# Will this change to a Trainium2 kernel pass its check?

The kernel runs 3 model parts in a row (tinystar, lstm, stablelm) on the 8 cores of one Trainium2 chip. It is written with Tile and Bass and kept as a source tree under src/, which a build step joins into one file. The check builds it, runs it in the instruction-level simulator with the race detector on, and compares the outputs with a reference. The source before the change passes.

## The change

~~~diff
--- a/src/duet.py
+++ b/src/duet.py
@@ -83,15 +83,18 @@
     def turned_mix(self, half):
         return lambda s: self.decode.turn(s, half)
     def ahead(self):
-        return {0: {FORGET: (self.warm(3),)}, 2: {FORGET: (self.own_rows(1),), IN: (self.first_rows(1),)}, 5: {FORGET: (self.weigh(1),)},
+        return {0: {FORGET: (self.warm(3),)}, 1: {IN: (self.release,)}, 2: {FORGET: (self.own_rows(1),), IN: (self.first_rows(1),)}, 5: {FORGET: (self.weigh(1),)},
                 7: {FORGET: (self.taken(1),), CELL: (self.total(0), self.total(1)), OUT: (self.turned_mix(0), self.turned_mix(1))}}
+    def release(self, s):
+        s.early(s.act, self.ls.xsend)
+        s.hand(s.act, self.ls.xsend)
     def turned(self, s):
         heads.turned(s, self.arena, self.c, self.sl)
     def pieces(self):
         low, high, y0, y1 = (0, 1), (2, 3), list(self.outputs.y0.values()), self.outputs.y1
         return (
-            (self.second_drive, self.pump(2), self.warm(4), self.turn(9)),
-            (self.own_inputs(0), self.pump(2), self.drive(1, low + high), self.own_rows(0), self.first_rows(0), self.drive(2, low), self.decode.prepare,
+            (self.second_drive, self.pump(2), self.drive(1, low), self.warm(2), self.turn(9)),
+            (self.own_inputs(0), self.pump(2), self.drive(1, high), self.own_rows(0), self.first_rows(0), self.drive(2, low), self.decode.prepare,
              self.turn(3), self.stored(y0[0])),
             (self.pump(3), self.drive(2, high), self.drive(3, low + high), self.warm(4, 7), self.own_inputs(1), self.fold(1), self.own_inputs(2)),
             (self.pump(2), self.turned, self.fold(2), self.qkv(0), self.qkv(1), self.rotate, self.stored(y0[1])),
@@ -109,17 +112,15 @@
         store = lambda *ns: [lambda: out.store_tokens(*ns)]
         mixes = [lambda h=h: self.exchange.gather(sl.mixall[h][:].rearrange("p r u b -> p r (u b)"), sl.mixt[h][:].rearrange("p u b -> p (u b)"))
                  for h in range(2)]
-        ahead = {2: [lambda: self.exchange.gather(sl.x[:], ls.first[:])], 7: mixes}
-        inputs = lambda i: [lambda: start.send_inputs(ls, self.exchange, i)]
-        behind = (inputs(1) + first(0), inputs(2) + first(1) + store(0), [], first(2) + store(1), first(3, 0), first(4) + store(2, 3), first(5) + store(4),
-                  self.rows_sent(1) + store(5) + [lambda i=i: out.store_rows(i, act=True) for i in range(2)])
+        ahead = {1: [lambda: start.send_inputs(ls, self.exchange, 2)], 2: [lambda: self.exchange.gather(sl.x[:], ls.first[:])], 7: mixes}
+        behind = (first(0), first(1) + store(0), [], first(2) + store(1), first(3, 0), first(4) + store(2, 3), first(5) + store(4),
+                  store(5) + [lambda: out.store_rows(0, act=True)])
         return [(ahead.get(n, []), b) for n, b in enumerate(behind)]
-    def rows_sent(self, *pairs):
-        return [lambda: self.exchange.to_first(*(self.outputs.rows(self.ls, i) for i in pairs))]
     def run(self, outputs):
         self.outputs = outputs
         lanes, arena, c, ls, sl, ahead = self.lanes, self.arena, self.c, self.ls, self.sl, self.ahead()
-        start.send_inputs(ls, self.exchange, 0)
+        for i in range(2):
+            start.send_inputs(ls, self.exchange, i)
         with Section(lanes, "start_state") as s:
             start.start_state(s, arena, c, ls)
             for n in (1, 2):
@@ -137,10 +138,11 @@
             output.run(lanes, arena, sl, half)
         with Section(lanes, "rows") as s:
             self.own_rows(7)(s)
-        rows = [outputs.rows(ls, *at) for at in ((2,), (3, 0), (3, 1))]
+        rows = [outputs.rows(ls, *at) for at in ((1,), (2,), (3, 0), (3, 1))]
         last = [(sl.y2all[half][part], sl.y2[half][part], lambda r, half=half, part=part: sl.y2all[half][part, r, :], range(8))
                 for half, part in enumerate((slice(0, 64), slice(64, 128)))]
-        self.exchange.to_first(*rows[:2], *last, rows[2], settle=ls.y0[:])
+        self.exchange.to_first(*rows[:3], *last, rows[3], settle=ls.y0[:])
+        outputs.store_rows(1, act=True)
         for at in ((2,), (3, 0), (3, 1)):
             outputs.store_rows(*at)
         for half in range(2):
--- a/src/lstm/config.py
+++ b/src/lstm/config.py
@@ -3,7 +3,7 @@
 FT = 6
 FIRST_I, PER = 32, 12
 IN, FORGET, CELL, OUT = range(4)
-AHEAD = (2, 4, 2)
+AHEAD = (2, 2, 4)
 def sent(n):
     i = 0
     while n >= AHEAD[i]:
~~~

## Review

The change moves gathers of inputs, adds a release piece in the IN quarter of step 1 and sets AHEAD to (2, 2, 4). What do the functions around the schedule in src/duet.py look like before the change?

~~~text
$ cat -n src/duet.py | sed -n '1,80p'
1	from src.common import norm
2	from src.common.order import Section
3	from src.common.types import Act
4	from src.common.warm import warm
5	from src.lstm import cell, project, start, steps
6	from src.lstm.config import CELL, FORGET, IN, OUT
7	from src.stablelm import attend, heads, load, output
8	class Early:
9	    def __init__(self, lanes, arena, c, ls, sl, keys, ins, vectors):
10	        self.arena, self.c, self.ls, self.sl, self.keys, self.ins, self.lane = arena, c, ls, sl, keys, ins, vectors
11	    def vectors(self, s):
12	        load.small(s, self.ins, self.sl, self.lane)
13	    def columns(self, s):
14	        load.columns(s, self.arena, self.c, self.sl, 4)
15	    def hidden(self, s):
16	        self.keys.turn(s, 20)
17	    def wait(self, s):
18	        heads.shift(s, self.arena, self.c, self.sl, 0, 4)
19	        heads.fold(s, self.sl, 0)
20	    def hand_over(self, s, ready):
21	        start.turned(s, self.arena, self.c, self.ls, ready)
22	class Duet:
23	    def __init__(self, lanes, arena, c, ls, sl, keys, stream, exchange):
24	        self.lanes, self.arena, self.c, self.ls, self.sl, self.stream, self.exchange = lanes, arena, c, ls, sl, stream, exchange
25	        self.keys, self.decode, self.own = keys, attend.Decode(lanes.nc, arena, c, sl), lanes.dma()
26	    def turn(self, n):
27	        return lambda s: self.keys.turn(s, n)
28	    def pump(self, n, behind=False):
29	        def piece(s):
30	            if behind:
31	                s.sp.wait(s.dve, s.dve.n)
32	            self.stream.pump(s, n, 2)
33	        return piece
34	    def drive(self, i, quarters, step=(0, 1)):
35	        return lambda s: cell.drive(s, self.arena, self.ls, i, quarters, step)
36	    def second_drive(self, s):
37	        self.drive(0, range(4), (1,))(s)
38	    def fold(self, n):
39	        return lambda s: heads.fold(s, self.sl, n)
40	    def warm(self, n, bank=5):
41	        def piece(s):
42	            warm(s, self.arena, bank, self.c.ident[:], self.ls.w_back[:, 0, :], n)
43	            s.done(s.pe, self.c.ident)
44	        return piece
45	    def stored(self, *tensors):
46	        return lambda s: s.hold(s.dve, s.stated + 1, *tensors)
47	    def own_inputs(self, i):
48	        return lambda s: project.own_columns(s, self.c, self.ls, s.dve, i)
49	    def own_rows(self, *steps):
50	        def piece(s):
51	            for i, n in enumerate(steps):
52	                project.rows(s, self.arena, self.c, self.ls, n, 7 - i % 2, s.dve if i % 2 else s.act)
53	        return piece
54	    def first_rows(self, n):
55	        return lambda s: project.first_rows(s, self.arena, self.ls, n, 6)
56	    def own_columns(self, s):
57	        load.own_input(s, self.c, self.sl, self.own)
58	    def qkv(self, part):
59	        return lambda s: heads.project(s, self.arena, self.c, self.sl, part)
60	    def rotate(self, s):
61	        heads.rotate(s, self.sl)
62	    def queries(self, s):
63	        heads.spread(s, self.arena, self.c, self.sl, self.decode)
64	    def new_scores(self, s):
65	        heads.new_scores(s, self.arena, self.sl)
66	    def scores(self, g):
67	        return lambda s: self.decode.scores(s, g)
68	    def rows(self, *groups):
69	        return lambda s: self.decode.rows(s, *groups)
70	    def weigh(self, g):
71	        return lambda s: self.decode.weigh(s, g)
72	    def spread(self, g):
73	        return lambda s: self.decode.spread(s, g)
74	    def mixed(self, g):
75	        return lambda s: self.decode.mix(s, g)
76	    def taken(self, half):
77	        def piece(s):
78	            self.decode.take(s, 2 * half)
79	            self.decode.take(s, 2 * half + 1)
80	        return piece
~~~

Lines 1 to 80 showed the pieces of Duet, among them drive, own_inputs and first_rows, but not yet the schedule. How do pieces, sends and run put them in order, and where does each gather stand?

~~~text
$ cat -n src/duet.py | sed -n '80,155p'
80	        return piece
81	    def total(self, half):
82	        return lambda s: self.decode.total(s, half)
83	    def turned_mix(self, half):
84	        return lambda s: self.decode.turn(s, half)
85	    def ahead(self):
86	        return {0: {FORGET: (self.warm(3),)}, 2: {FORGET: (self.own_rows(1),), IN: (self.first_rows(1),)}, 5: {FORGET: (self.weigh(1),)},
87	                7: {FORGET: (self.taken(1),), CELL: (self.total(0), self.total(1)), OUT: (self.turned_mix(0), self.turned_mix(1))}}
88	    def turned(self, s):
89	        heads.turned(s, self.arena, self.c, self.sl)
90	    def pieces(self):
91	        low, high, y0, y1 = (0, 1), (2, 3), list(self.outputs.y0.values()), self.outputs.y1
92	        return (
93	            (self.second_drive, self.pump(2), self.warm(4), self.turn(9)),
94	            (self.own_inputs(0), self.pump(2), self.drive(1, low + high), self.own_rows(0), self.first_rows(0), self.drive(2, low), self.decode.prepare,
95	             self.turn(3), self.stored(y0[0])),
96	            (self.pump(3), self.drive(2, high), self.drive(3, low + high), self.warm(4, 7), self.own_inputs(1), self.fold(1), self.own_inputs(2)),
97	            (self.pump(2), self.turned, self.fold(2), self.qkv(0), self.qkv(1), self.rotate, self.stored(y0[1])),
98	            (self.own_columns, self.pump(2), self.queries, self.scores(0), self.pump(1), self.rows(0), self.new_scores, self.scores(1), self.weigh(0),
99	             self.rows(1)),
100	            (self.pump(2), self.scores(2), self.scores(3), self.rows(2), self.spread(0), self.rows(3), self.weigh(2), self.qkv(2), self.mixed(0), self.weigh(3),
101	             self.spread(1), self.stored(*y0[2:4])),
102	            (self.pump(3), self.mixed(1), self.spread(2), self.own_rows(3), self.spread(3), self.mixed(2), self.taken(0), self.decode.new_share, self.mixed(3),
103	             self.stored(y0[4])),
104	            (self.own_rows(2, 4, 5, 6), self.stored(y0[5], y1[0])),
105	        )
106	    def sends(self):
107	        ls, sl, out = self.ls, self.sl, self.outputs
108	        first = lambda n, *rows: [lambda: self.exchange.to_first(*(out.rows(ls, i) for i in rows), kept=[out.tokens(ls, n)])]
109	        store = lambda *ns: [lambda: out.store_tokens(*ns)]
110	        mixes = [lambda h=h: self.exchange.gather(sl.mixall[h][:].rearrange("p r u b -> p r (u b)"), sl.mixt[h][:].rearrange("p u b -> p (u b)"))
111	                 for h in range(2)]
112	        ahead = {2: [lambda: self.exchange.gather(sl.x[:], ls.first[:])], 7: mixes}
113	        inputs = lambda i: [lambda: start.send_inputs(ls, self.exchange, i)]
114	        behind = (inputs(1) + first(0), inputs(2) + first(1) + store(0), [], first(2) + store(1), first(3, 0), first(4) + store(2, 3), first(5) + store(4),
115	                  self.rows_sent(1) + store(5) + [lambda i=i: out.store_rows(i, act=True) for i in range(2)])
116	        return [(ahead.get(n, []), b) for n, b in enumerate(behind)]
117	    def rows_sent(self, *pairs):
118	        return [lambda: self.exchange.to_first(*(self.outputs.rows(self.ls, i) for i in pairs))]
119	    def run(self, outputs):
120	        self.outputs = outputs
121	        lanes, arena, c, ls, sl, ahead = self.lanes, self.arena, self.c, self.ls, self.sl, self.ahead()
122	        start.send_inputs(ls, self.exchange, 0)
123	        with Section(lanes, "start_state") as s:
124	            start.start_state(s, arena, c, ls)
125	            for n in (1, 2):
126	                heads.shift(s, arena, c, sl, n, 1 + n)
127	            c.table(s, Act.Exp)
128	        for n, (pieces, sends) in enumerate(zip(self.pieces(), self.sends())):
129	            steps.run(lanes, arena, c, ls, n, self.stream, self.exchange, pieces, sends, ahead.get(n, {}))
130	            if n == 2:
131	                with Section(lanes, "statistics") as s:
132	                    heads.statistics(s, sl)
133	                norm.power(lanes, c, sl, self.exchange.cc.last_trigger)
134	                with Section(lanes, "centre") as s:
135	                    heads.centre(s, sl)
136	        for half in range(2):
137	            output.run(lanes, arena, sl, half)
138	        with Section(lanes, "rows") as s:
139	            self.own_rows(7)(s)
140	        rows = [outputs.rows(ls, *at) for at in ((2,), (3, 0), (3, 1))]
141	        last = [(sl.y2all[half][part], sl.y2[half][part], lambda r, half=half, part=part: sl.y2all[half][part, r, :], range(8))
142	                for half, part in enumerate((slice(0, 64), slice(64, 128)))]
143	        self.exchange.to_first(*rows[:2], *last, rows[2], settle=ls.y0[:])
144	        for at in ((2,), (3, 0), (3, 1)):
145	            outputs.store_rows(*at)
146	        for half in range(2):
147	            outputs.store_last(sl.y2all[half], half)
~~~

Where in src/ are AHEAD, sent, xt, xsend, rows_sent, send_inputs and drive used?

~~~text
$ grep -rnE 'AHEAD|sent\(|\bxt\b|xsend|rows_sent|send_inputs|\.drive\(|\bsent\b|\.first\b|\.release|\.early\(|def early' src
src/duet.py:35:        return lambda s: cell.drive(s, self.arena, self.ls, i, quarters, step)
src/duet.py:37:        self.drive(0, range(4), (1,))(s)
src/duet.py:94:            (self.own_inputs(0), self.pump(2), self.drive(1, low + high), self.own_rows(0), self.first_rows(0), self.drive(2, low), self.decode.prepare,
src/duet.py:96:            (self.pump(3), self.drive(2, high), self.drive(3, low + high), self.warm(4, 7), self.own_inputs(1), self.fold(1), self.own_inputs(2)),
src/duet.py:112:        ahead = {2: [lambda: self.exchange.gather(sl.x[:], ls.first[:])], 7: mixes}
src/duet.py:113:        inputs = lambda i: [lambda: start.send_inputs(ls, self.exchange, i)]
src/duet.py:115:                  self.rows_sent(1) + store(5) + [lambda i=i: out.store_rows(i, act=True) for i in range(2)])
src/duet.py:117:    def rows_sent(self, *pairs):
src/duet.py:122:        start.send_inputs(ls, self.exchange, 0)
src/schedule.py:9:from src.lstm.config import AHEAD, STEPS
src/schedule.py:17:SENDS = 2 + 2 * 2 + len(AHEAD) + STEPS + 6 + 1 + STEPS // 2 + 1 + 2 + 2 + 1
src/schedule.py:42:        tinystar_load.first(s, ins, c, ts, lanes.dma())
src/schedule.py:47:    buffers = [*(t[:] for t in (*ts.kvall, *ts.htx, ts.partx, *ls.xt, *ls.state, sl.x, *sl.mixall, *sl.y2all)), *outputs.buffers()]
src/common/stream.py:34:        self.loads, self.sent = [], 0
src/common/stream.py:41:        for load in self.loads[self.sent:self.sent + n]:
src/common/stream.py:42:            lane = self.rings[self.sent % RING]
src/common/stream.py:52:            self.sent += 1
src/common/order.py:52:        self.early(self.sp, *tensors)
src/common/order.py:53:    def early(self, lane, *tensors):
src/lstm/config.py:6:AHEAD = (2, 4, 2)
src/lstm/config.py:7:def sent(n):
src/lstm/config.py:9:    while n >= AHEAD[i]:
src/lstm/config.py:10:        n, i = n - AHEAD[i], i + 1
src/lstm/start.py:4:from src.lstm.config import AHEAD, FIRST_I, KT, PER, SEQS
src/lstm/start.py:6:    out = p.xsend[:].rearrange("p s f b -> p f s b")
src/lstm/start.py:13:        s.hand(lane, p.xsend)
src/lstm/start.py:18:def send_inputs(p, exchange, i):
src/lstm/start.py:19:    first, n = sum(AHEAD[:i]), AHEAD[i]
src/lstm/start.py:20:    exchange.gather(p.xt[i][:], p.xsend[:, first:first + n].rearrange("p n f b -> p (n f b)"))
src/lstm/project.py:5:from src.lstm.config import FT, KT, PER, SEQS, sent
src/lstm/project.py:9:    src = p.xt[i][:].rearrange("p r (n f b) -> p n f r b", f=FT, b=PER)[:, :, bass.ds(c.pid % FT, 1)]
src/lstm/project.py:14:    s.done(lane, p.xt[i])
src/lstm/project.py:23:    i, at = sent(n)
src/lstm/project.py:40:    out = p.first[part, :]
src/lstm/project.py:46:    s.hand(s.dve, p.first)
src/lstm/cell.py:2:from src.lstm.config import CELL, FORGET, FT, IN, KT, OUT, SEQS, sent
src/lstm/cell.py:24:    s.done(s.pe, p.w_in, *(p.xt[sent(2 * i + t)[0]] for t in steps), arena.pairs[PAIR[i]])
src/lstm/plan.py:3:from src.lstm.config import AHEAD, FT, HID, KT, PER, SEQS, STEPS, sent
src/lstm/plan.py:6:        i, at = sent(n)
src/lstm/plan.py:7:        return self.xt[i][:].rearrange("p r (n f b) -> p n f r b", f=FT, b=PER)[:, at, k]
(49 lines in all)
~~~

config.sent maps a step to a part and an offset by AHEAD, and send_inputs gathers xt[i] from the xsend columns of that part. How does steps.run place ahead sends, behind sends, pieces and the hooks of ahead()?

~~~text
$ cat -n src/lstm/steps.py | sed -n '1,80p'
1	from src.common.order import Section
2	from src.lstm import cell
3	def run(lanes, arena, c, p, n, stream, exchange, pieces, sends, ahead):
4	    i, t = divmod(n, 2)
5	    with Section(lanes, f"step{n}") as s:
6	        s.early(s.pe, arena.pairs[cell.PAIR[i]])
7	        s.early(s.act, p.gate, p.prod, arena.pairs[cell.PAIR[i]])
8	        s.early(s.dve, p.gate, p.prod, *p.cell, p.send[t])
9	        state = p.state[n - 1] if n else p.h0t
10	        if n == 0:
11	            for q in cell.ORDER:
12	                cell.back(s, arena, p, 0, 0, q, state)
13	        def add(q):
14	            for piece in ahead.get(q, ()):
15	                piece(s)
16	            if n == 0:
17	                cell.drive(s, arena, p, 0, (q,), (0,))
18	                return s.pe.n
19	            return s.pe.mark(cell.back(s, arena, p, i, t, q, state))
20	        cell.advance(s, arena, p, i, t, add)
21	        s.give(p.w_back.name, s.pe)
22	        s.done(s.pe, p.w_back, state, arena.pairs[cell.PAIR[i]])
23	        s.stated = s.dve.n - 1
24	        stream.behind(s, s.dve, s.stated)
25	        for piece in pieces:
26	            piece(s)
27	    for send in sends[0]:
28	        send()
29	    exchange.gather(p.state[n][:], p.send[t][:])
30	    for send in sends[1]:
31	        send()
~~~

sends[0] runs after the step's section closes, at lines 27-28 of src/lstm/steps.py. What do cell.drive, cell.fold and the gate functions in src/lstm/cell.py read, and in which PSUM banks do they write?

~~~text
$ cat -n src/lstm/cell.py | sed -n '1,80p'
1	from src.common.types import P, Act, Alu
2	from src.lstm.config import CELL, FORGET, FT, IN, KT, OUT, SEQS, sent
3	PAIR = (0, 1, 0, 2)
4	ORDER = (FORGET, IN, CELL, OUT)
5	def gate(arena, i, t, q):
6	    bank = t if q in (FORGET, CELL) else 1 - t
7	    return arena.bank(2 * PAIR[i] + bank)[:, q * SEQS:(q + 1) * SEQS]
8	def inner(q):
9	    return 1.0 if q == CELL else 0.5
10	def fold(s, p):
11	    both = p.w_in[:, 0:2, :]
12	    s.dve.mark(s.lanes.nc.vector.tensor_tensor(both, both, p.w_in[:, FT:KT, :], Alu.add))
13	    s.hand(s.dve, p.w_in)
14	def drive(s, arena, p, i, quarters, steps=(0, 1)):
15	    nc = s.lanes.nc
16	    s.claim(s.pe, ("gates", PAIR[i]))
17	    for q in quarters:
18	        for t in steps:
19	            out = gate(arena, i, t, q)
20	            for k in range(FT):
21	                last = nc.tensor.matmul(out, lhsT=p.w_in[:, k, q * P:(q + 1) * P], rhs=p.inputs(2 * i + t, k), start=i > 0 and q == IN and k == 0,
22	                                        stop=False, skip_group_check=True)
23	    s.pe.mark(last)
24	    s.done(s.pe, p.w_in, *(p.xt[sent(2 * i + t)[0]] for t in steps), arena.pairs[PAIR[i]])
25	def back(s, arena, p, i, t, q, state):
26	    for k in range(KT):
27	        last = s.lanes.nc.tensor.matmul(gate(arena, i, t, q), lhsT=p.w_back[:, k, q * P:(q + 1) * P], rhs=state[:, k, :],
28	                                        start=i + t == 0 and q in (FORGET, IN) and k == 0, stop=k == KT - 1, skip_group_check=True)
29	    return last
30	def advance(s, arena, p, i, t, add):
31	    nc = s.lanes.nc
32	    old, new = p.cell[t], p.cell[1 - t]
33	    over = {CELL: FORGET, OUT: IN}
34	    read = {}
35	    for q in ORDER:
36	        if q in over:
37	            s.pe.wait(s.act, read[over[q]])
38	        s.act.wait(s.pe, add(q))
39	        read[q] = s.act.mark(nc.scalar.activation(p.gate[:, q, :], gate(arena, i, t, q), Act.Tanh, bias=p.b_gate[:, q:q + 1], scale=inner(q)))
40	        if q == IN:
41	            s.dve.wait(s.act, read[FORGET])
42	            s.dve.mark(nc.vector.scalar_tensor_tensor(p.prod[:, 1, :], p.gate[:, FORGET, :], 1.0, old[:], Alu.add, Alu.mult))
43	        if q == CELL:
44	            s.dve.wait(s.act, read[q])
45	            s.dve.mark(nc.vector.scalar_tensor_tensor(p.prod[:, 0, :], p.gate[:, IN, :], 1.0, p.gate[:, q, :], Alu.add, Alu.mult))
46	            s.dve.wait_self()
47	            summed = s.dve.mark(nc.vector.tensor_tensor(p.prod[:, 1, :], p.prod[:, 0, :], p.prod[:, 1, :], Alu.add))
48	    s.give(("gates", PAIR[i]), s.act)
49	    s.done(s.act, arena.pairs[PAIR[i]])
50	    s.act.wait(s.dve, summed)
51	    n = s.act.mark(nc.scalar.activation(p.prod[:, 0, :], p.prod[:, 1, :], Act.Tanh, scale=0.5))
52	    s.dve.wait(s.act, read[OUT])
53	    s.dve.mark(nc.vector.tensor_scalar(p.gate[:, OUT, :], p.gate[:, OUT, :], 0.5, 0.5, Alu.mult, Alu.add))
54	    s.dve.wait_self()
55	    s.dve.mark(nc.vector.tensor_scalar(new[:], p.prod[:, 1, :], 0.5, None, Alu.mult))
56	    s.dve.wait(s.act, n)
57	    s.hand(s.act, p.gate, p.prod)
58	    s.done(s.act, p.b_gate)
59	    s.dve.mark(nc.vector.tensor_tensor(p.send[t][:], p.gate[:, OUT, :], p.prod[:, 0, :], Alu.mult))
60	    s.hand(s.dve, p.send[t])
61	    s.dve.mark(nc.vector.engine_nop())
62	    s.hand(s.dve, p.gate, p.prod, *p.cell)
~~~

With AHEAD (2, 2, 4), sent(4) is (2, 0), so drive(2, low) in step 1 reads xt[2]. The schedule lists xt among the buffers at line 47 of src/schedule.py. What is done with those buffers?

~~~text
$ cat -n src/schedule.py | sed -n '1,80p'
1	from src.common.arena import Arena
2	from src.common.consts import Consts
3	from src.common.exchange import Exchange
4	from src.common.order import Lanes
5	from src.common.stream import RING, Stream
6	from src.duet import Duet, Early
7	from src.outputs import Outputs
8	from src.lstm import load as lstm_load
9	from src.lstm.config import AHEAD, STEPS
10	from src.lstm.plan import Plan as LstmPlan
11	from src.stablelm import load as stablelm_load
12	from src.stablelm.keys import Keys
13	from src.stablelm.plan import Plan as StablelmPlan
14	from src.tinystar import layers as tinystar
15	from src.tinystar import load as tinystar_load
16	from src.tinystar.plan import Plan as TinystarPlan
17	SENDS = 2 + 2 * 2 + len(AHEAD) + STEPS + 6 + 1 + STEPS // 2 + 1 + 2 + 2 + 1
18	DMAS = RING + 5
19	def all_loads(ins, c, ts, ls, sl):
20	    first, second = tinystar_load.loads(ins, ts, 0), tinystar_load.loads(ins, ts, 1)
21	    keys = stablelm_load.cache(sl.raw, ins["stablelm_k_past"])
22	    values = stablelm_load.cache(sl.values, ins["stablelm_v_past"])
23	    w_q, w_k, w_v, w_o = stablelm_load.weights(ins, sl)
24	    slots = ts.slots.tensors
25	    for i, load in enumerate(values[12:]):
26	        load.over(sl.keys[i])
27	    for i, slot in ((0, 1), (2, 2), (4, 3), (6, 4)):
28	        for load in values[i:i + 2]:
29	            load.over(slots[slot])
30	    w_back, w_in, h0a, h0b, c0, b_in, b_out, w_own = lstm_load.loads(ins, c, ls)
31	    for slot, loads in ((0, w_q), (5, w_k), (6, (c0, *w_v))):
32	        for load in loads:
33	            load.over(slots[slot])
34	    return [*first, *second[:3], w_back, w_in, h0a, h0b, b_in, b_out, w_own, *second[3:], c0, *w_k, *keys[:12], *w_q, *keys[12:15], *w_v,
35	            *values[:2], keys[15], *values[2:], *w_o]
36	def run(tc, ins, outs):
37	    nc = tc.nc
38	    arena, lanes = Arena(nc), Lanes(tc, DMAS)
39	    ts, ls, sl = TinystarPlan(arena), LstmPlan(arena), StablelmPlan(arena)
40	    stream = Stream(lanes)
41	    def first(s, c):
42	        tinystar_load.first(s, ins, c, ts, lanes.dma())
43	    c = Consts(lanes, arena, first, (*ts.rows, ls.b_out, sl.bias))
44	    outputs = Outputs(nc, outs, c.pid)
45	    stream.add(all_loads(ins, c, ts, ls, sl))
46	    keys, vectors = Keys(sl), [lanes.dma() for _ in range(2)]
47	    buffers = [*(t[:] for t in (*ts.kvall, *ts.htx, ts.partx, *ls.xt, *ls.state, sl.x, *sl.mixall, *sl.y2all)), *outputs.buffers()]
48	    with Exchange(tc, SENDS, buffers) as exchange:
49	        tinystar.run(lanes, arena, c, ts, stream, exchange, ins, vectors, ls.y0, Early(lanes, arena, c, ls, sl, keys, ins, vectors[1]))
50	        Duet(lanes, arena, c, ls, sl, keys, stream, exchange).run(outputs)
~~~

The inputs(n, k) function in src/lstm/plan.py picks xt by sent(n). How are xt, xsend and the other tiles of the LSTM placed there?

~~~text
$ cat -n src/lstm/plan.py | sed -n '1,70p'
1	from src.common.types import BF16, F32, P
2	from src.common.norm import STATS
3	from src.lstm.config import AHEAD, FT, HID, KT, PER, SEQS, STEPS, sent
4	class Plan:
5	    def inputs(self, n, k):
6	        i, at = sent(n)
7	        return self.xt[i][:].rearrange("p r (n f b) -> p n f r b", f=FT, b=PER)[:, at, k]
8	    def __init__(self, arena):
9	        early = arena.region("act", skip=3072)
10	        self.xt = [early.take(f"ls_xt{i}", [P, 8, n * FT * PER], BF16) for i, n in enumerate(AHEAD)]
11	        act = arena.region("act", skip=12 * 1024)
12	        self.state = [act.take(f"ls_state{i}", [P, KT, SEQS], BF16) for i in range(STEPS)]
13	        h0t = act.at
14	        self.h0t = act.take("ls_h0t", [P, KT, SEQS], BF16)
15	        at = h0t
16	        self.xown = []
17	        for i, n in enumerate(AHEAD):
18	            self.xown.append(arena.place(f"ls_xown{i}", [P, n, SEQS], BF16, at))
19	            at += n * SEQS * 2
20	        act = arena.region("act", skip=36 * 1024)
21	        self.send = [act.take(f"ls_send{i}", [P, SEQS], BF16) for i in range(2)]
22	        self.cell = [act.take(f"ls_cell{i}", [P, SEQS], F32) for i in range(2)]
23	        self.gate = act.take("ls_gate", [P, 4, SEQS], F32)
24	        self.prod = act.take("ls_prod", [P, 2, SEQS], F32)
25	        self.xsend = act.take("ls_xsend", [P, STEPS, FT, PER], BF16)
26	        self.y1 = [act.take(f"ls_y1{i}", [SEQS, 2, P], BF16) for i in range(3)] + [act.take(f"ls_y13{i}", [SEQS, 1, P], BF16) for i in range(2)]
27	        self.y0 = arena.region("act", skip=46080).take("y0", [P, FT * P], BF16)
28	        const = arena.region("const", skip=11 * 1024)
29	        self.w_own = const.take("ls_w_own", [P, KT, P], BF16)
30	        self.b_out = const.take("ls_b_out", [P, P], BF16)
31	        self.b_in = const.take("ls_b_in", [4, P], BF16)
32	        self.b_gate = const.take("ls_b_gate", [P, 4], F32)
33	        self.natural = const.take("ls_natural", [SEQS, SEQS], BF16)
34	        raw = arena.region("raw")
35	        self.w_in = raw.take("ls_w_in", [P, KT, 4 * P], BF16)
36	        self.w_back = raw.take("ls_w_back", [P, KT, 4 * P], BF16)
37	        keys = arena.region("keys", skip=60 * 1024 + P)
38	        self.h0 = [keys.take(f"ls_h0{i}", [SEQS, HID // 2], BF16) for i in range(2)]
39	        late = arena.region("ring", skip=62 * 1024)
40	        self.c0 = late.take("ls_c0", [SEQS, P], BF16)
41	        self.first = late.take("ls_first", [P, P // 2 + STATS], F32)
42	    def rows(self, n):
43	        return (self.y1[n // 2], n % 2) if n < STEPS - 2 else (self.y1[n - 3], 0)
~~~

plan.py places xt[0], xt[1], xt[2] from 3072 bytes into act, 8*6*12*2 = 1152 bytes a step, so the new parts begin at 3072, 5376 and 7680. All are shared_outs of the collective. What does gather in src/common/exchange.py wait for and trigger?

~~~text
$ cat -n src/common/exchange.py | sed -n '1,60p'
1	from concourse import mybir
2	from concourse.replica_groups import get_cc_xor_peer_info
3	from src.common.types import CORES, GROUPS
4	NODE = 128
5	class Exchange:
6	    def __init__(self, tc, sems, buffers):
7	        self.tc, self.used = tc, 0
8	        self.open = tc.collective(replica_groups=GROUPS, shared_outs=buffers, sems=sems)
9	    def __enter__(self):
10	        self.cc = self.open.__enter__()
11	        self.own = self.cc.sems[-1]
12	        return self
13	    def __exit__(self, *args):
14	        if args[0] is None:
15	            assert self.used + 1 == len(self.cc.sems), f"{self.used} sends"
16	        return self.open.__exit__(*args)
17	    def gather(self, every, mine, pattern="R p f -> S p R f", hold=False):
18	        sem = self.cc.sems[self.used]
19	        self.used += 1
20	        inc = self.cc.remote_dma_broadcast_einops(every, mine, remote_sem=sem, repeat=pattern)
21	        self.cc.wait_inc(sem, inc, acquire=[every], block_collective=hold)
22	    def to_peer(self, other, mine):
23	        sem = self.cc.sems[self.used]
24	        self.used += 1
25	        for arm in self.tc.SwitchCoreId([mybir.EngineType.Pool], n=NODE):
26	            peer = get_cc_xor_peer_info(arm.logical, 2)
27	            self.cc.remote_dma(other, mine, remote_sem=sem, pid=peer.peer_pid, routing_id=peer.peer_routing_id, dma_engine_mask=peer.peer_dma_mask)
28	        self.cc.wait_inc(sem, get_cc_xor_peer_info(0, 2).peer_dma_mask.bit_count(), acquire=[other])
29	    def to_first(self, *sends, kept=(), settle=None):
30	        sends = (*kept, *sends)
31	        sems = self.cc.sems[self.used:self.used + len(sends)]
32	        self.used += len(sends)
33	        peers = [get_cc_xor_peer_info(r, r) for r in range(CORES)]
34	        for arm in self.tc.SwitchCoreId([mybir.EngineType.Pool], n=NODE):
35	            r = arm.logical % CORES
36	            peer = get_cc_xor_peer_info(arm.logical, r)
37	            for sem, (every, mine, slot, cores) in zip(sems, sends):
38	                if r in cores:
39	                    own = self.own if any(mine is other[1] for other in kept) else None
40	                    self.cc.remote_dma(slot(r), mine, remote_sem=sem, pid=peer.peer_pid, routing_id=peer.peer_routing_id,
41	                                       dma_engine_mask=peer.peer_dma_mask, local_sem=own)
42	                if r == 0:
43	                    self.cc.wait_inc(sem, sum(peers[q].peer_dma_mask.bit_count() for q in cores), acquire=[every])
44	            if settle is not None:
45	                self.cc.wait_inc(self.own, peer.peer_dma_mask.bit_count(), acquire_for_writing=[settle], block_collective=True)
~~~

gather issues a broadcast and a wait_inc that acquires the landing tensor. Where does lib refuse or report a read of a tile that has no writer?

~~~text
$ grep -rnE 'uninitiali[sz]ed|never written|unwritten|before (it|they) (is|are|was) written|no writer|stale tile|read[- ]before[- ]write' lib/concourse
(library or docs, not printed)
~~~

The simulator's stub, bass_interp_rust.pyi 453 to 463, describes a check, on by default, that a read finds bytes last written through the tensor it reads. Whether a landing tensor counts as written by the trigger or by the marker is still open. Where is wait_inc defined in lib/concourse/tile.py, with acquire?

~~~text
$ grep -rnE 'def wait_inc|def _sent|overwritten|before (it|they) sends|write-after-read|WAR' lib/concourse/tile.py
(library or docs, not printed)
~~~

lib/concourse/tile.py line 727 defines wait_inc. Does wait_inc with acquire bind just the readers that follow it?

~~~text
$ cat -n lib/concourse/tile.py | sed -n '727,800p'
(library or docs, not printed)
~~~

A buffer named in acquire= is held for the arrivals in whatever this core reads from it or writes to it afterwards; a read ahead of the wait_inc is not among these. xt[2] in the new layout lies at 7680 to 12288 bytes of act. Which tinystar tensors lie there, by src/tinystar/plan.py, so that the bytes read before the gather are known?

~~~text
$ cat -n src/tinystar/plan.py | sed -n '1,40p'
1	from src.common.stream import Slots
2	from src.common.types import BF16, F32, P
3	from src.tinystar.config import B_Q, D, E, G_M, GROUPS, JT, KT, LAYERS, UT, VECTORS
4	class Plan:
5	    def __init__(self, arena):
6	        act = arena.region("act")
7	        self.x = [act.take(f"ts_x{name}", [P, D], BF16) for name in ("h", "l")]
8	        self.kvall = [act.take("ts_kvall0", [P, 8, P], BF16)]
9	        wkv = [act.at]
10	        self.wkv = [act.take("ts_wkv0", [P, KT, P], BF16)]
11	        act = arena.region("act", skip=12 * 1024)
12	        self.kvall.append(act.take("ts_kvall1", [P, 8, P], BF16))
13	        wkv.append(act.at)
14	        self.wkv.append(act.take("ts_wkv1", [P, KT, P], BF16))
15	        self.xn = act.take("ts_xn", [P, D], BF16)
16	        self.ht = act.take("ts_ht", [P, KT, P], BF16)
17	        self.qt = act.take("ts_qt", [P, GROUPS, 512], BF16)
18	        self.kt = act.take("ts_kt", [P, JT, P], BF16)
19	        self.kv = act.take("ts_kv", [P, P], BF16)
20	        self.vrow = act.take("ts_vrow", [P, JT, P], BF16)
21	        self.vt = act.take("ts_vt", [P, JT, E + 2], BF16)
22	        self.st = act.take("ts_st", [P, 2, 6], F32)
23	        self.mv = act.take("ts_mv", [P, 2], F32)
24	        self.rstd = act.take("ts_rstd", [P, 1], F32)
25	        self.top = act.take("ts_top", [P, 12], BF16)
26	        pt = act.at
27	        self.pt = [act.take(f"ts_pt{i}", [P, 512], BF16) for i in range(4)]
28	        self.htx = [arena.place(f"ts_htx{l}", [P, KT, P], BF16, at) for l, at in enumerate(wkv)]
29	        self.part, self.partx = (arena.place(f"ts_{name}", [P, D], BF16, pt + at) for name, at in (("part", 0), ("partx", 2048)))
30	        self.inv = act.take("ts_inv", [P, 4], F32)
31	        self.quotient = act.take("ts_quotient", [P, 4, E], BF16)
32	        self.mix = act.take("ts_mix", [P, KT, P], BF16)
33	        self.x32 = act.take("ts_x32", [P, D], F32)
34	        self.hid = act.take("ts_hid", [P, 2, UT, P], BF16)
35	        self.tokens = arena.region("act", skip=37 * 1024).take("ts_tokens", [P, D], BF16)
36	        const = arena.region("const", skip=2048)
37	        self.mask = const.take("ts_mask", [P, 2 * P], BF16)
38	        late = arena.region("act", skip=43904)
39	        assert act.at <= late.at
40	        self.maskt = late.take("ts_maskt", [P, 2, P], BF16)
~~~

ts_kvall0 starts at 3072 (2*768*2 if D is 768, likely) and ts_wkv0 follows it at 5120, so ts_wkv0 likely ends at 6656, below xt[2] at 7680. The read of xt[2] in step 1 stands ahead of its gather, and no wait covers it. A read of bytes without a writer weighs most, a race with the arrival less. What does the check report?

## Verdict

1. AHEAD becomes (2, 2, 4). By config.sent, steps 4 and 5 move from xt[1] to xt[2], places 0 and 1.
2. Step 1 keeps drive(2, low). cell.drive reads inputs(4) and inputs(5), thus xt[2] (plan.py 5-7).
3. Before, that read met xt[1], gathered behind step 0. Now send_inputs(2) is in ahead[1], and steps.py 27-28 issue it after the section of step 1 has closed. wait_inc's acquire holds later accesses of xt[2] for the arrivals, and the PE read stands ahead of it, so that read has no wait for the arrival.
4. release hands xsend on Act in step 1. It concerns the source of the send and does not protect xt[2].
5. xt[2] starts at 3072 + 4*1152 = 7680 in act. The tinystar tensors in front of 12 KB likely end at 6656 (D = 768), so the bytes are likely unwritten. With its default check on, the simulator raises if a matmul such as drive's reads SBUF bytes that are unwritten or were last written through another tensor.
6. drive(1, low) in step 0 reads xt[1], now gathered ahead of start_state, so that read is covered. warm takes bank 5; other writers of pair 1 between the halves were not all read.
7. Open: xt[1] over ts_wkv0 and ts_htx0 with the earlier send, and the later rows sends. Open too: whether arrivals could reach xt[2] before the read, which would make it a data race. The trigger follows the section in order, so the bad read weighs most.

Forecast: bad read.

## The check

~~~text
tile_stack_tinystar_lstm_stablelm.py: 35 modules, 1838 lines
E   concourse.bass_interp.WorkerFailure: Worker process crashed during simulation: 1 (exit code 1), 2 (exit code 1), 3 (exit code 1), 4 (exit code 1), 5 (exit code 1), 6 (exit code 1), 7 (exit code 1), 8 (exit code 1)
E   Worker 1 raised RuntimeError: Attempt to read data for sbuf tensor timed_kernel/ls_xt2_146 (id: 59) accessed memory that's uninitialized [len(self.mem_ids) = 195]
E   caused by RuntimeError: in instruction I-3310: OpDebugInfo(OpDebugInfoData { op_name: None, tensorizer_id: None, filename: Some("tile_stack_tinystar_lstm_stablelm.py"), lineno: Some(360), bass_funcname: Some("lstm_cell__drive"), kernel_name: Some("test_tile_stack_tinystar_lstm_stablelm:timed_kernel"), 
E   (The other workers' errors are in this exception's `raised`, and on stderr.)
1 failed
~~~

## Finding the cause

The check names ls_xt2, read uninitialised by lstm_cell__drive, which confirms the read in step 1. What do rows, store_rows and buffers in src/outputs.py read?

~~~text
$ cat -n src/outputs.py | sed -n '1,75p'
1	from src.common.types import BF16, P
2	from src.lstm.config import SEQS, STEPS
3	from src.tinystar.config import D
4	TOKENS = ((0, 1), (2, 3), (4,), (5,), (6,), (7,))
5	class Outputs:
6	    def __init__(self, nc, outs, pid):
7	        self.nc, self.outs, self.pid = nc, outs, pid
8	        self.y0 = {cores: nc.dram_tensor(f"y0all{cores[0]}", [P, len(cores), D], BF16) for cores in TOKENS}
9	        self.y1 = [nc.dram_tensor(f"y1all{i}", [SEQS, 2, 8 * P], BF16) for i in range(STEPS // 2)]
10	    def buffers(self):
11	        return [t[:, :, :] for t in (*self.y0.values(), *self.y1)]
12	    def tokens(self, ls, n):
13	        cores = TOKENS[n]
14	        return self.y0[cores][:, :, :], ls.y0[:], lambda r: self.y0[cores][:, r - cores[0], :], cores
15	    def rows(self, ls, i, t=None):
16	        if t is None:
17	            return self.y1[i][:, :, :], ls.y1[i][:], lambda r: self.y1[i][:, :, r * P:(r + 1) * P], range(8)
18	        return self.y1[i][:, t, :], ls.y1[i + t][:, 0, :], lambda r: self.y1[i][:, t, r * P:(r + 1) * P], range(8)
19	    def store_tokens(self, *ns):
20	        for n in ns:
21	            cores = TOKENS[n]
22	            rows = self.outs[0].rearrange("(i c) d -> i c d", c=8)[:, cores[0]:cores[-1] + 1, :]
23	            self.nc.sync.dma_start(out=rows, in_=self.y0[cores][:, :, :], max_dma_last_dim=512, cond=self.pid < 1)
24	    def store_rows(self, i, *steps, act=False):
25	        for t in steps or range(2):
26	            first = (2 * i + t) * SEQS
27	            rows = self.outs[1][first:first + SEQS, :].rearrange("(b r) n -> b r n", r=8)
28	            (self.nc.scalar if act else self.nc.sync).dma_start(out=rows, in_=self.y1[i][:, t, :].rearrange("(r b) n -> b r n", r=8), cond=self.pid < 1)
29	    def store_last(self, y2, half):
30	        rows = slice(half * 64, half * 64 + 64)
31	        self.nc.scalar.dma_start(out=self.outs[2][rows, :], in_=y2[rows].rearrange("b r n -> b (r n)"), cond=self.pid < 1)
~~~

What do pieces, ahead and sends in src/duet.py now show for steps 0 to 2, where the low half of drive(2) would have to move behind the gather of xt[2]?

~~~text
$ cat -n src/duet.py | sed -n '83,152p'
83	    def turned_mix(self, half):
84	        return lambda s: self.decode.turn(s, half)
85	    def ahead(self):
86	        return {0: {FORGET: (self.warm(3),)}, 1: {IN: (self.release,)}, 2: {FORGET: (self.own_rows(1),), IN: (self.first_rows(1),)}, 5: {FORGET: (self.weigh(1),)},
87	                7: {FORGET: (self.taken(1),), CELL: (self.total(0), self.total(1)), OUT: (self.turned_mix(0), self.turned_mix(1))}}
88	    def release(self, s):
89	        s.early(s.act, self.ls.xsend)
90	        s.hand(s.act, self.ls.xsend)
91	    def turned(self, s):
92	        heads.turned(s, self.arena, self.c, self.sl)
93	    def pieces(self):
94	        low, high, y0, y1 = (0, 1), (2, 3), list(self.outputs.y0.values()), self.outputs.y1
95	        return (
96	            (self.second_drive, self.pump(2), self.drive(1, low), self.warm(2), self.turn(9)),
97	            (self.own_inputs(0), self.pump(2), self.drive(1, high), self.own_rows(0), self.first_rows(0), self.drive(2, low), self.decode.prepare,
98	             self.turn(3), self.stored(y0[0])),
99	            (self.pump(3), self.drive(2, high), self.drive(3, low + high), self.warm(4, 7), self.own_inputs(1), self.fold(1), self.own_inputs(2)),
100	            (self.pump(2), self.turned, self.fold(2), self.qkv(0), self.qkv(1), self.rotate, self.stored(y0[1])),
101	            (self.own_columns, self.pump(2), self.queries, self.scores(0), self.pump(1), self.rows(0), self.new_scores, self.scores(1), self.weigh(0),
102	             self.rows(1)),
103	            (self.pump(2), self.scores(2), self.scores(3), self.rows(2), self.spread(0), self.rows(3), self.weigh(2), self.qkv(2), self.mixed(0), self.weigh(3),
104	             self.spread(1), self.stored(*y0[2:4])),
105	            (self.pump(3), self.mixed(1), self.spread(2), self.own_rows(3), self.spread(3), self.mixed(2), self.taken(0), self.decode.new_share, self.mixed(3),
106	             self.stored(y0[4])),
107	            (self.own_rows(2, 4, 5, 6), self.stored(y0[5], y1[0])),
108	        )
109	    def sends(self):
110	        ls, sl, out = self.ls, self.sl, self.outputs
111	        first = lambda n, *rows: [lambda: self.exchange.to_first(*(out.rows(ls, i) for i in rows), kept=[out.tokens(ls, n)])]
112	        store = lambda *ns: [lambda: out.store_tokens(*ns)]
113	        mixes = [lambda h=h: self.exchange.gather(sl.mixall[h][:].rearrange("p r u b -> p r (u b)"), sl.mixt[h][:].rearrange("p u b -> p (u b)"))
114	                 for h in range(2)]
115	        ahead = {1: [lambda: start.send_inputs(ls, self.exchange, 2)], 2: [lambda: self.exchange.gather(sl.x[:], ls.first[:])], 7: mixes}
116	        behind = (first(0), first(1) + store(0), [], first(2) + store(1), first(3, 0), first(4) + store(2, 3), first(5) + store(4),
117	                  store(5) + [lambda: out.store_rows(0, act=True)])
118	        return [(ahead.get(n, []), b) for n, b in enumerate(behind)]
119	    def run(self, outputs):
120	        self.outputs = outputs
121	        lanes, arena, c, ls, sl, ahead = self.lanes, self.arena, self.c, self.ls, self.sl, self.ahead()
122	        for i in range(2):
123	            start.send_inputs(ls, self.exchange, i)
124	        with Section(lanes, "start_state") as s:
125	            start.start_state(s, arena, c, ls)
126	            for n in (1, 2):
127	                heads.shift(s, arena, c, sl, n, 1 + n)
128	            c.table(s, Act.Exp)
129	        for n, (pieces, sends) in enumerate(zip(self.pieces(), self.sends())):
130	            steps.run(lanes, arena, c, ls, n, self.stream, self.exchange, pieces, sends, ahead.get(n, {}))
131	            if n == 2:
132	                with Section(lanes, "statistics") as s:
133	                    heads.statistics(s, sl)
134	                norm.power(lanes, c, sl, self.exchange.cc.last_trigger)
135	                with Section(lanes, "centre") as s:
136	                    heads.centre(s, sl)
137	        for half in range(2):
138	            output.run(lanes, arena, sl, half)
139	        with Section(lanes, "rows") as s:
140	            self.own_rows(7)(s)
141	        rows = [outputs.rows(ls, *at) for at in ((1,), (2,), (3, 0), (3, 1))]
142	        last = [(sl.y2all[half][part], sl.y2[half][part], lambda r, half=half, part=part: sl.y2all[half][part, r, :], range(8))
143	                for half, part in enumerate((slice(0, 64), slice(64, 128)))]
144	        self.exchange.to_first(*rows[:3], *last, rows[3], settle=ls.y0[:])
145	        outputs.store_rows(1, act=True)
146	        for at in ((2,), (3, 0), (3, 1)):
147	            outputs.store_rows(*at)
148	        for half in range(2):
149	            outputs.store_last(sl.y2all[half], half)
~~~

A move of drive(2, low) to step 2 puts its start matmul on banks 0 and 1 after step 1. Who claims gates or uses banks 0, 1 and pair 0 in src/stablelm?

~~~text
$ grep -rnE '"gates"|bank16\(|bank\(|pairs\[|BANK' src/stablelm
src/stablelm/output.py:8:        ps, pair = arena.bank(2 + 2 * half)[rows, 0:OWN], arena.pairs[1 + half]
src/stablelm/attend.py:23:        s.claim(s.pe, bank, ("gates", bank // 2))
src/stablelm/attend.py:24:        ps = self.arena.bank(bank)[:, 0:P].rearrange("p (h b) -> p h b", b=PER)
src/stablelm/attend.py:38:        s.done(s.pe, p.qx, self.arena.pairs[bank // 2], *p.keys[PARTS * g:PARTS * (g + 1)])
src/stablelm/attend.py:40:        return self.arena.bank(SCORES[g])[:, P:2 * P]
src/stablelm/attend.py:45:            counts.append(moves.copy(s, s.act, p.scores[:, g, :], self.arena.bank(SCORES[g])[:, 0:P]))
src/stablelm/attend.py:46:            s.done(s.act, p.scores, self.arena.pairs[SCORES[g] // 2])
src/stablelm/attend.py:51:            s.done(s.pe, p.scores, self.arena.pairs[SCORES[g] // 2], self.c.ident32)
src/stablelm/attend.py:53:        nc, p, pair = self.nc, self.p, self.arena.pairs[SCORES[g] // 2]
src/stablelm/attend.py:90:        s.claim(s.pe, bank, ("gates", bank // 2))
src/stablelm/attend.py:92:        ps = self.arena.bank(bank)[:, 0:8 * PER].rearrange("p (b n) -> p n b", n=8)
src/stablelm/attend.py:102:        s.done(s.pe, p.px[g], self.arena.pairs[bank // 2], *p.values[PARTS * g:PARTS * (g + 1)])
src/stablelm/attend.py:104:        p, pair = self.p, self.arena.pairs[MIX[g] // 2]
src/stablelm/attend.py:105:        src = self.arena.bank(MIX[g])[:, 0:8 * PER].rearrange("p (b h s) -> p s h b", h=HEADS, s=2)
src/stablelm/attend.py:119:        s.give(6, s.dve, regroup(s, p, self.arena.bank(6), p.stat[:, 5, :], p.stat[:, 6, :], 0))
src/stablelm/attend.py:120:        s.done(s.pe, self.arena.pairs[3])
src/stablelm/attend.py:121:        s.done(s.dve, self.arena.pairs[3])
src/stablelm/attend.py:129:        nc, p, pair = self.nc, self.p, self.arena.pairs[0]
src/stablelm/attend.py:134:        ps = self.arena.bank(half)[rows, 0:OWN]
src/stablelm/attend.py:146:        out = self.arena.bank16(bank)[:, 0:P]
src/stablelm/attend.py:152:        s.done(s.pe, p.mixb, self.c.ident, self.arena.pairs[3])
src/stablelm/attend.py:154:        s.done(s.dve, p.mixb, self.arena.pairs[3])
src/stablelm/load.py:16:    ps = arena.bank16(bank)[:, 0:n]
src/stablelm/load.py:32:    s.done(s.pe, p.rows, arena.pairs[bank // 2])
src/stablelm/load.py:33:    s.done(s.dve, p.gain, p.shift, p.cs, p.cs16, p.stack, p.place, p.quarter, c.ident, arena.pairs[bank // 2])
src/stablelm/heads.py:16:        n = moves.turn(s, c, arena.bank16(6 + h), [p.xn[:, k * P:(k + 1) * P] for k in tiles])
src/stablelm/heads.py:18:        moves.copy_after(s, lane, out, arena.bank16(6 + h)[:, 0:len(tiles) * P], (s.pe, n))
src/stablelm/heads.py:21:        s.done(lane, p.ht, arena.pairs[3])
src/stablelm/heads.py:22:    s.done(s.pe, p.xn, c.ident, arena.pairs[3])
src/stablelm/heads.py:25:    ps = arena.bank(bank)[:, 0:2]
src/stablelm/heads.py:40:    s.done(s.pe, w, p.shift, arena.pairs[bank // 2])
src/stablelm/heads.py:41:    s.done(s.dve, p.bias, p.shifted, c.ident, arena.pairs[bank // 2])
src/stablelm/heads.py:55:    ps = arena.bank(bank)[:, 0:OWN]
src/stablelm/heads.py:66:    s.done(s.pe, p.w[n], p.bias, c.ones, arena.pairs[3])
src/stablelm/heads.py:67:    s.done(lane, p.qkv, arena.pairs[3])
src/stablelm/heads.py:98:    ps = arena.bank16(6)[:, 0:2 * P]
src/stablelm/heads.py:106:        s.done(lane, p.qx, arena.pairs[3])
src/stablelm/heads.py:107:    s.done(s.pe, p.qd, c.ident, arena.pairs[3])
src/stablelm/heads.py:115:    s.give(7, s.dve, regroup(s, p, arena.bank(7), p.stat[:, 7, :], p.stat[:, 0, :], 0))
src/stablelm/heads.py:116:    s.done(s.pe, arena.pairs[3])
(41 lines in all)
~~~

src/duet.py lines 97 and 115 print the conflict: the low half of drive(2) runs in step 1, the gather of part 2 behind it. In step 2 the first drive already reads xt[2] for the high half, and pair 0 is free of cell.advance there. Does the kernel pass with the low half moved into step 2?

The message names ls_xt2, read uninitialised by cell.drive. With AHEAD (2, 2, 4) in src/lstm/config.py, sent(4) and sent(5) give part 2, so drive(2, low) in step 1 (src/duet.py line 97) reads xt[2]. Its gather is the entry ahead[1] at line 115, and src/lstm/steps.py lines 27-28 issue it after the section of step 1. wait_inc holds later reads for the arrivals, so this earlier read has no wait, and the bytes had no writer on the core when PE read them. Before the change steps 4 and 5 lay in xt[1], gathered behind step 0. The new AHEAD with the unmoved drive(2, low) set it off. The patch lets step 2, which follows the gather, do all quarters of drive(2).

~~~diff
--- a/src/duet.py
+++ b/src/duet.py
@@ -94,9 +94,9 @@
         low, high, y0, y1 = (0, 1), (2, 3), list(self.outputs.y0.values()), self.outputs.y1
         return (
             (self.second_drive, self.pump(2), self.drive(1, low), self.warm(2), self.turn(9)),
-            (self.own_inputs(0), self.pump(2), self.drive(1, high), self.own_rows(0), self.first_rows(0), self.drive(2, low), self.decode.prepare,
+            (self.own_inputs(0), self.pump(2), self.drive(1, high), self.own_rows(0), self.first_rows(0), self.decode.prepare,
              self.turn(3), self.stored(y0[0])),
-            (self.pump(3), self.drive(2, high), self.drive(3, low + high), self.warm(4, 7), self.own_inputs(1), self.fold(1), self.own_inputs(2)),
+            (self.pump(3), self.drive(2, low + high), self.drive(3, low + high), self.warm(4, 7), self.own_inputs(1), self.fold(1), self.own_inputs(2)),
             (self.pump(2), self.turned, self.fold(2), self.qkv(0), self.qkv(1), self.rotate, self.stored(y0[1])),
             (self.own_columns, self.pump(2), self.queries, self.scores(0), self.pump(1), self.rows(0), self.new_scores, self.scores(1), self.weigh(0),
              self.rows(1)),
~~~

The kernel likely passes: drive(2) reads xt[2] in step 2, behind its gather, and the quarters keep their order, so that IN still starts banks 0 and 1 before the others add. The remaining risk is the earlier send of xt[1] or the moved rows sends.

~~~text
tile_stack_tinystar_lstm_stablelm.py: 35 modules, 1838 lines
Relative error of output 0 in the simulator: 4.566e-03
Relative error of output 1 in the simulator: 4.889e-03
Relative error of output 2 in the simulator: 6.002e-03
1 passed
~~~

The fix was run again with one part left out at a time (lines of the changed kernel):
- src/duet.py:97: needed; without it: E   concourse.bass_interp.WorkerFailure: Worker process crashed during simulation: 1 (exit code 1), 2 (exit code 1), 3 (exit code 1), 4 (exit code 1), 5 (exit code 1), 6 (exit code 1), 7 (exit code 1)
- src/duet.py:99: needed; without it: E   AssertionError: relative error 1.544276e-01 > 2e-2 in output 1

## Why

With AHEAD (2, 2, 4), sent(4) and sent(5) give part 2, so drive(2, low) among the step 1 pieces of src/duet.py read xt[2]. Its gather stood in the sends' ahead[1], which src/lstm/steps.py issues after the section of step 1 closes. The check stopped with ls_xt2 uninitialized in lstm_cell__drive. With all quarters of drive(2) in step 2, the kernel passed; with the part at line 97 left out, workers crashed again. No run put AHEAD back or moved the gather, so the runs do not separate these from the place of the drive. In the source before the change and in the version that passed, the drives reading a part of xt stood behind its gather in program order, while in the version that failed drive(2, low) stood ahead of it.

Read before the verdict: src/duet.py:1-80, src/duet.py:80-155, src/lstm/steps.py:1-80, src/lstm/cell.py:1-80, src/schedule.py:1-80, src/lstm/plan.py:1-70, src/common/exchange.py:1-60, lib/concourse/tile.py:727-800, src/tinystar/plan.py:1-40.
